# Will this change to a Trainium2 kernel pass its check?

The kernel runs 3 model parts in a row (ditxl, bertb, codegen350) on the 8 cores of one Trainium2 chip. It is written with Tile and Bass and kept as a source tree under src/, which a build step joins into one file. The check builds it, runs it in the instruction-level simulator with the race detector on, and compares the outputs with a reference. The source before the change passes.

## The change

~~~diff
--- a/src/bertb/config.py
+++ b/src/bertb/config.py
@@ -3,11 +3,12 @@
 AUG = 64
 SCALE = 0.125
 EPS = 1e-5
-HC = 24
+HC = 12
+V = 2 * HC
 def pair(rank):
     return rank if rank < 6 else rank - 6
 B_V, B_O, G_A, B_A, B_DOWN, G_M, B_M, B_Q, B_K = 0, 6, 12, 18, 24, 30, 36, 42, 44
-C_GA, C_BA, C_UP, C_DOWN, ROWS = 46, 54, 62, 66, 74
+C_GA, C_BA, C_UP, ROWS = 46, 54, 62, 66
 BROWS, WQKV, WO = 18, 20, 23
-WUP, WDN = (25, 26, 27, 28), (29, 30, 31, 32)
+WUP, WDN = (25, 26), (27, 28)
 
--- a/src/bertb/ff.py
+++ b/src/bertb/ff.py
@@ -1,9 +1,16 @@
+from src.common import exchange
 from src.common.kernel import ACT, ALU
 from src.common.norm_t import Norm, affine, center, copies, mean_pe, scaled, variance
 from src.common.stream import RING
 from src.bertb import config as c
-UP, DOWN, STATS = (4, 5, 6), (7, 0), (4, 5)
-PER = c.HC // 3
+UP, OWN, OTHER, STATS = (4, 5, 6), (0, 4), (7, 5), (6, 7)
+PER = c.V // 3
+FIRST = 4
+def exchange_pair(k):
+    t, s = k.t, k.s
+    exchange.to_pair(k, [
+        (t.b_x1p[:], t.b_x1[:], s.x_pair0, [(s.bo_dve, 12)]), (t.b_shp[:], t.b_sh[:], s.x_pair1, [(s.bs_dve, 1), (s.bu_act, 4)]),
+    ])
 def up(k):
     t, s, pe, act = k.t, k.s, k.pe, k.act
     pe.wait_ge(s.rows_u, 16)
@@ -12,19 +19,20 @@
         if q == 2:
             pe.wait_ge(s.bo_dve, 5)
         for i in range(PER):
-            m = PER * q + i
+            m = (PER * q + i) % c.HC
             pe.matmul(at(q, i), t.b_up[:], t.ident[: c.HC, m : m + 1].to_broadcast([c.HC, c.L]), start=i == 0, stop=False, skip_group_check=True)
+    for n in c.WUP:
+        pe.wait_ge(k.ring[n % RING], 16 * (n // RING + 1))
     for q in range(3):
         for i in range(PER):
-            m = PER * q + i
-            if m % 6 == 0:
-                n = c.WUP[m // 6]
-                w = (t.b_wup0, t.b_wup1, t.b_wup2, t.b_wup3)[m // 6]
-                pe.wait_ge(k.ring[n % RING], 16 * (n // RING + 1))
+            v = PER * q + i
+            m, x = v % c.HC, t.b_x1 if v < c.HC else t.b_x1p
+            if v == c.HC:
+                pe.wait_ge(s.x_pair0, exchange.RECV)
             for j in range(c.KC):
-                if m == 0:
+                if v == 0:
                     pe.wait_ge(s.bo_dve, 7 + j)
-                last = pe.matmul(at(q, i), w[:, j, 128 * (m % 6) : 128 * (m % 6) + 128], t.b_x1[:, j, :], start=False, stop=j == c.KC - 1, skip_group_check=True)
+                last = pe.matmul(at(q, i), t.b_wup[:, j, 128 * m : 128 * m + 128], x[:, j, :], start=False, stop=j == c.KC - 1, skip_group_check=True)
         last.then_inc(s.bu_pe, 1)
         act.wait_ge(s.bu_pe, q + 1)
         act.activation(t.b_hid[:, PER * q : PER * q + PER, :], k.bank(UP[q])[:, : PER * c.L].rearrange("p (m l) -> p m l", l=c.L), ACT.Gelu_apprx_tanh).then_inc(s.bu_act, 1)
@@ -32,31 +40,44 @@
     t, s, dve = k.t, k.s, k.dve
     dve.wait_ge(s.bo_dve, 12)
     dve.tensor_tensor(t.b_xb[:], t.b_x1[:], t.b_cols[:, c.B_DOWN : c.B_DOWN + 6].unsqueeze(2).to_broadcast([128, c.KC, c.L]), ALU.add).then_inc(s.bd_dve, 1)
+def products(k, banks, tokens, chunks, a):
+    t = k.t
+    for f in range(3):
+        out, at = k.bank(banks[a])[:, c.L * f : c.L * f + c.L], 128 * (3 * a + f)
+        for m in chunks:
+            last = k.pe.matmul(out, t.b_wdn[:, m, at : at + 128], t.b_hid[:, c.HC * tokens + m, :], start=m == 0 and f == 0, stop=m == c.HC - 1, skip_group_check=True)
+    return last
 def down(k):
-    t, s, pe, dve = k.t, k.s, k.pe, k.dve
-    for q in range(3):
-        pe.wait_ge(s.bu_act, q + 1)
-        if q == 0:
-            pe.wait_ge(s.up_act, 10)
-        for n in ((0, 1), (2,), (3,))[q]:
-            n = c.WDN[n]
-            pe.wait_ge(k.ring[n % RING], 16 * (n // RING + 1))
-        for f in range(c.KC):
-            out = k.bank(DOWN[f // 3])[:, c.L * (f % 3) : c.L * (f % 3) + c.L]
-            for j in range(PER * q, PER * q + PER):
-                w = (t.b_wdn0, t.b_wdn1, t.b_wdn2, t.b_wdn3)[j // 6]
-                last = pe.matmul(out, w[:, j % 6, 128 * f : 128 * f + 128], t.b_hid[:, j, :], start=j == 0 and f % 3 == 0, stop=j == c.HC - 1, skip_group_check=True)
-            if q == 2 and f % 3 == 2:
-                last.then_inc(s.bd_pe, 1)
+    t, s, pe, act, dve = k.t, k.s, k.pe, k.act, k.dve
+    half = lambda banks, a: k.bank(banks[a])[:, : 3 * c.L].rearrange("p (f l) -> p f l", l=c.L)
+    for n in c.WDN:
+        pe.wait_ge(k.ring[n % RING], 16 * (n // RING + 1))
+    pe.wait_ge(s.up_act, 10)
+    pe.wait_ge(s.bu_act, 1)
+    for a in range(2):
+        products(k, OWN, 0, range(FIRST), a)
+    pe.wait_ge(s.bu_act, 3)
+    for a in range(2):
+        products(k, OTHER, 1, range(c.HC), a).then_inc(s.bd_pe, 1)
+    dve.wait_ge(s.bd_pe, 1)
+    dve.tensor_copy(t.b_sh[:, :3, :], half(OTHER, 0)).then_inc(s.bs_dve, 1)
+    act.wait_ge(s.bd_pe, 2)
+    act.copy(t.b_sh[:, 3:, :], half(OTHER, 1)).then_inc(s.bu_act, 1)
+    for a in range(2):
+        products(k, OWN, 0, range(FIRST, c.HC), a).then_inc(s.bd_pe, 1)
     dve.wait_ge(s.bd_dve, 1)
-    for g in range(2):
-        dve.wait_ge(s.bd_pe, g + 1)
-        f = slice(3 * g, 3 * g + 3)
-        out = k.bank(DOWN[g])[:, : 3 * c.L].rearrange("p (f l) -> p f l", l=c.L)
-        dve.tensor_tensor(t.b_r[:, f, :], out, t.b_xb[:, f, :], ALU.add).then_inc(s.bd_dve, 1)
+    for a in range(2):
+        f = slice(3 * a, 3 * a + 3)
+        dve.wait_ge(s.bd_pe, 3 + a)
+        dve.tensor_tensor(t.b_r[:, f, :], half(OWN, a), t.b_xb[:, f, :], ALU.add).then_inc(s.bs_dve, 1)
+    dve.wait_ge(s.x_pair1, exchange.RECV)
+    for a in range(2):
+        f = slice(3 * a, 3 * a + 3)
+        dve.wait_ge(s.bs_dve, 2 + a)
+        dve.tensor_tensor(t.b_r[:, f, :], t.b_r[:, f, :], t.b_shp[:, f, :], ALU.add).then_inc(s.bd_dve, 1)
 def ln(k):
     t, s = k.t, k.s
-    return Norm(t.b_r[:], t.b_rb[:], t.b_c[:], t.b_sq[:], t.b_rstd[:], t.b_t[:], t.eps5[:], c.D, STATS, (s.bd_pe, s.bd_dve, s.bd_act), {"pe": 2, "dve": 1, "act": 0})
+    return Norm(t.b_r[:], t.b_rb[:], t.b_c[:], t.b_sq[:], t.b_rstd[:], t.b_t[:], t.eps5[:], c.D, STATS, (s.bd_pe, s.bd_dve, s.bd_act), {"pe": 4, "dve": 1, "act": 0})
 def ln_start(k):
     m = ln(k)
     copies(k, m, 2), mean_pe(k, m, 2), center(k, m, 2)
--- a/src/bertb/load.py
+++ b/src/bertb/load.py
@@ -1,13 +1,13 @@
 from src.common.stream import issue, issue_by_rank
 from src.bertb import config as c
-ROW_DMAS = 11
+ROW_DMAS = 10
 def rows(k):
     t, sp = k.t, k.sp
     sp.wait_ge(k.s.su_pool, 9)
     for at, name, n in (
         (c.B_V, "bertb_b_v", 6), (c.B_O, "bertb_b_o", 6), (c.G_A, "bertb_g_a", 6), (c.B_A, "bertb_b_a", 6), (c.B_DOWN, "bertb_b_down", 6),
         (c.G_M, "bertb_g_m", 6), (c.B_M, "bertb_b_m", 6), (c.C_GA, "codegen350_g_a", 8), (c.C_BA, "codegen350_b_a", 8),
-        (c.C_UP, "codegen350_b_up", 4), (c.C_DOWN, "codegen350_b_down", 8),
+        (c.C_UP, "codegen350_b_up", 4),
     ):
         sp.dma_start(t.b_rows[at : at + n, :], k.ins[name].rearrange("(n p) -> n p", p=128)).then_inc(k.s.rows_b, 16)
     sp.dma_start(t.b_up[:], k.ins["bertb_b_up"].rearrange("(n p) -> n p", p=128)).then_inc(k.s.rows_u, 16)
@@ -19,13 +19,11 @@
         return small + [(t.b_wqkv[:, i], g("w_" + n)[:, at].rearrange("(k p) n -> p k n", p=128)) for i, n in enumerate("qkv")]
     issue_by_rank(k, c.BROWS, 5, mine)
     issue(k, c.WO, [(t.b_wo[:], g("w_o").rearrange("(k p) n -> p k n", p=128))])
-def cut(k, i):
-    g = lambda n: k.ins["bertb_" + n].rearrange("(k p) n -> p k n", p=128)
-    t = k.t
-    up, dn = (t.b_wup0, t.b_wup1, t.b_wup2, t.b_wup3)[i], (t.b_wdn0, t.b_wdn1, t.b_wdn2, t.b_wdn3)[i]
-    return (up[:], g("w_up")[:, :, 768 * i : 768 * i + 768]), (dn[:], g("w_down")[:, 6 * i : 6 * i + 6, :])
-def up(k, i):
-    issue(k, c.WUP[i], [cut(k, i)[0]])
-def down(k, i):
-    issue(k, c.WDN[i], [cut(k, i)[1]])
+def ff(k, first, name, tile):
+    w, n = k.ins["bertb_" + name].rearrange("(k p) n -> p k n", p=128), tile.shape[1] // 2
+    issue(k, first, [(tile[:, n * i : n * i + n], w[:, n * i : n * i + n]) for i in range(2)])
+def up(k):
+    ff(k, c.WUP[0], "w_up", k.t.b_wup)
+def down(k):
+    ff(k, c.WDN[0], "w_down", k.t.b_wdn)
 
--- a/src/bertb/plan.py
+++ b/src/bertb/plan.py
@@ -1,24 +1,21 @@
 from concourse import mybir
 from src.common.arena import run
-from src.bertb.config import D, E, FF, HC, KC, L, NT, ROWS, T
+from src.bertb.config import D, E, HC, KC, L, NT, ROWS, T, V
 BF, F32 = mybir.dt.bfloat16, mybir.dt.float32
 def columns(at):
     return run(at, ("b_rows", [ROWS, 128], BF, "load", "qkv"), ("b_cols", [128, ROWS], F32, "qkv", "cout"), ("b_up", [HC, 128], BF, "load", "bup"))
-UP, DN = [128, KC, 768], [128, 6, D]
 def first(at):
     return run(
         at,
         ("b_wqkv", [128, 3, KC, 128], BF, "load", "bqkv"), ("b_wo", [128, KC, D], BF, "load", "boproj"), ("b_pT", [128, 2, NT, T], BF, "battn", "battn"),
-        ("b_wup0", UP, BF, "load", "bup"), ("b_wup1", UP, BF, "load", "bup"),
+        ("b_wup", [128, KC, 128 * HC], BF, "load", "bup"),
     )
 def ff(at):
-    return run(at, ("b_wup2", UP, BF, "oproj", "bup"), ("b_wup3", UP, BF, "oproj", "bup"), ("b_wdn0", DN, BF, "oproj", "bdn"))
-def over_round0(at):
-    return run(at, ("b_wdn3", DN, BF, "bqkv", "bdn"))
-def over_wo(at):
-    return run(at, ("b_wdn1", DN, BF, "upc", "bdn"), ("b_wdn2", DN, BF, "upc", "bdn"), ("b_out", [L, D], BF, "bout", "bout"))
+    return run(at, ("b_wdn", [128, HC, D], BF, "oproj", "bdn"))
+def rows(at):
+    return run(at, ("b_out", [L, D], BF, "bout", "bout"))
 def over_up(at):
-    return run(at, ("b_hid", [128, HC, L], BF, "bup", "bdn"))
+    return run(at, ("b_hid", [128, V, L], BF, "bup", "bdn"))
 def acts(at):
     ch = [128, KC, L]
     return run(
@@ -31,5 +28,6 @@
         ("b_xb", ch, F32, "bqkv", "bdn"), ("b_r", ch, F32, "boproj", "bdn"), ("b_rb", ch, BF, "boproj", "bdn"), ("b_c", ch, BF, "boproj", "bdn"),
         ("b_sq", ch, BF, "boproj", "bdn"), ("b_rstd", [128, L], F32, "boproj", "bdn"), ("b_t", ch, BF, "boproj", "bdn"),
         ("b_x1", ch, BF, "boproj", "bdn"), ("b_y", ch, BF, "bdn", "bout"),
+        ("b_x1p", ch, BF, "boproj", "bdn"), ("b_sh", ch, BF, "bdn", "bdn"), ("b_shp", ch, BF, "boproj", "bdn"),
     )
 
--- a/src/codegen350/config.py
+++ b/src/codegen350/config.py
@@ -5,5 +5,5 @@
 EPS = 1e-5
 PIECE = 24
 GROUP = 8
-KEYS = (34, 35, 24, 33)
+KEYS = (30, 31, 24, 29)
 
--- a/src/codegen350/plan.py
+++ b/src/codegen350/plan.py
@@ -15,14 +15,16 @@
     return run(at, (f"c_k{i}", CACHE, BF, first, "cattn"))
 def received(at):
     return run(at, ("c_ya", [128, 8, XC, 48], BF, "boproj", "cqkv"))
-def values(at, *pieces):
-    return run(at, *((f"c_v{i}", CACHE, BF, "bout", "cattn") for i in pieces))
+def values(at, first, *pieces):
+    return run(at, *((f"c_v{i}", CACHE, BF, first, "cattn") for i in pieces))
 def wo(at):
-    return run(at, ("c_wo", [128, 2, D], BF, "bout", "cout"))
+    return run(at, ("c_wo", [128, 2, D], BF, "battn", "cout"))
 def wqkv(at):
     return run(at, ("c_wqkv", [128, 3, KC, 128], BF, "bup", "cqkv"))
-def weights(at):
-    return run(at, ("c_wup", [128, KC, 512], BF, "bdn", "cattn"), ("c_wdn", [128, 4, D], BF, "bdn", "cout"))
+def wup(at):
+    return run(at, ("c_wup", [128, KC, 512], BF, "oproj", "cattn"))
+def wdn(at):
+    return run(at, ("c_wdn", [128, 4, D], BF, "bout", "cout"))
 def acts(at):
     f, x, h = "bdn", [128, XC, B], [128, B]
     return run(
--- a/src/common/exchange.py
+++ b/src/common/exchange.py
@@ -6,6 +6,16 @@
     k.pool.remote_dma_broadcast_einops(every, mine, sem, sent or k.s.sent, repeat=pattern)
 def scatter(k, every, mine, sem, pattern, sent=None):
     k.pool.remote_dma_broadcast_einops(every, mine, sem, sent or k.s.sent, rearrange=pattern)
+def to_pair(k, sends):
+    for arm in k.pool.switch_core_id(n=128):
+        there = logical_to_physical_core_id(arm.logical ^ 1)
+        mask = get_dma_mask_from_physical(logical_to_physical_core_id(arm.logical), there)
+        assert bin(mask).count("1") == RECV
+        peer = CoreAddress.from_physical(there)
+        for dst, src, sem, waits in sends:
+            for w, n in waits:
+                k.pool.wait_ge(w, n)
+            k.pool.remote_dma(dst, src, sem, k.s.sent_pair, peer.pnc, peer.rid, mask)
 def to_rank0(k, dst_of, src, sem, sent, own):
     for arm in k.pool.switch_core_id(n=128):
         rank = arm.logical % 8
--- a/src/common/sems.py
+++ b/src/common/sems.py
@@ -1,6 +1,6 @@
 from src.common.stream import NAMES as STREAM
 COMMON = (
-    "su_pool su_fix enda got0 end1 got1 end end2 late_q late_u late_f late_v sent sent_h2 sent_ff sent0 own0 sent1 "
+    "su_pool su_fix enda got0 end1 got1 end end2 late_q late_u late_f late_v sent sent_h2 sent_ff sent_pair sent0 own0 sent1 "
     "own1 sent2 own2 at_pe at_max at_row at_exp at_pv at_mix"
 ).split()
 DITXL = (
@@ -11,7 +11,7 @@
 ).split()
 BERTB = (
     "rows_b rows_u bc_pe bc_dve bf_dve x_hand0 x_hand1 bq_pe bq_act bq_dve x_bmix bo_pe bo_dve bo_act bu_pe bu_act "
-    "bd_pe bd_dve bd_act br_pe br_act x_y1_0"
+    "bd_pe bd_dve bd_act bs_dve br_pe br_act x_pair0 x_pair1 x_y1_0"
 ).split()
 CODEGEN350 = (
     "rows_c cr_pe cr_dve ck_pe ck_act ck_dve x_hand_c cl_pe cl_dve cl_act cq_pe cq_dve cq_act cs_pe cs_dve cs_act "
--- a/src/main.py
+++ b/src/main.py
@@ -16,6 +16,7 @@
         spec[layer + "_w_up"] = (None, ALL)
         spec[layer + "_b_up"] = (ALL,)
         spec[layer + "_w_down"] = (ALL, None)
+    spec["bertb_w_up"], spec["bertb_b_up"], spec["bertb_w_down"] = (None, "hbm"), ("hbm",), ("hbm", None)
     spec["codegen350_w_o"] = (ALL, None)
     spec["codegen350_k_past"] = (None, ALL, None, None)
     spec["codegen350_v_past"] = (None, ALL, None, None)
--- a/src/plan.py
+++ b/src/plan.py
@@ -14,31 +14,30 @@
 C_CONSTS, EARLY_AT = c.consts(at)
 EARLY, MIDDLE_AT = d.early(EARLY_AT)
 D_FF, b_ff_at = d.ff(EARLY_AT)
-B_FF, k0_at = b.ff(b_ff_at)
+B_FF, c_wup_at = b.ff(b_ff_at)
+C_WDN, _ = c.wdn(b_ff_at)
+C_WUP, k0_at = c.wup(c_wup_at)
 K0, k0_end = c.key(k0_at, 0, "oproj")
-B_ROUND0, round0_end = b.over_round0(EARLY_AT)
-C_RECEIVED, received_end = c.received(round0_end)
-C_WO, _ = c.wo(EARLY_AT)
-C_WEIGHTS, weights_end = c.weights(b_ff_at)
+V3, _ = c.values(EARLY_AT, "bqkv", 3)
+C_RECEIVED, received_end = c.received(EARLY_AT + 9216)
 MIDDLE, ROWS_AT = d.middle(MIDDLE_AT)
 ff_at = MIDDLE_AT + 20736
-B_OVER_WO, over_wo_end = b.over_wo(MIDDLE_AT)
-V012, _ = c.values(MIDDLE_AT, 0, 1, 2)
-V3, _ = c.values(b_ff_at + 18432, 3)
-C_VALUES = C_RECEIVED + V012 + V3 + C_WO
+V012, v_end = c.values(MIDDLE_AT, "upc", 0, 1, 2)
+B_ROWS, over_wo_end = b.rows(v_end)
 B_OVER_UP, k1_at = b.over_up(ff_at)
 K1, k1_end = c.key(k1_at, 1, "bup")
 ROWS, FIRST_AT = d.rows(ROWS_AT)
 B_ACTS, acts_end = b.acts(ROWS_AT)
+C_WO, _ = c.wo(ROWS_AT)
 B_FIRST, k2_at = b.first(FIRST_AT)
 C_WQKV, _ = c.wqkv(FIRST_AT)
 C_ACTS, c_acts_end = c.acts(FIRST_AT + 13824)
 K2, k3_at = c.key(k2_at, 2, "load")
 K3, end = c.key(k3_at, 3, "load")
-PLAN = CONST + D_COLS + B_COLS + C_CONSTS + EARLY + D_FF + B_FF + C_VALUES + C_WEIGHTS + MIDDLE + B_ROUND0 + B_OVER_WO + B_OVER_UP
-PLAN += C_WQKV + ROWS + B_ACTS + B_FIRST + C_ACTS + K0 + K1 + K2 + K3
+PLAN = CONST + D_COLS + B_COLS + C_CONSTS + EARLY + D_FF + B_FF + C_WDN + C_WUP + V3 + C_RECEIVED + MIDDLE + V012 + B_ROWS + B_OVER_UP
+PLAN += ROWS + B_ACTS + C_WO + B_FIRST + C_WQKV + C_ACTS + K0 + K1 + K2 + K3
 FREE = END - BASE - end
-assert received_end <= EARLY_AT + 2 * 6912 and k0_end <= MIDDLE_AT and weights_end <= k0_at and over_wo_end <= ff_at and k1_end <= ff_at + 10368
+assert received_end <= EARLY_AT + 2 * 6912 and k0_end <= MIDDLE_AT and over_wo_end <= ff_at and k1_end <= ff_at + 10368
 assert c_acts_end <= k2_at and acts_end <= FIRST_AT, (c_acts_end - k2_at, acts_end - FIRST_AT)
 assert FREE >= 0, FREE
 LOADED = {"late_f": {"c_wdn", "c_wo"}, "late_v": {"c_v0", "c_v1", "c_v2", "c_v3"}}
--- a/src/schedule.py
+++ b/src/schedule.py
@@ -73,7 +73,7 @@
     up.late(k, 3, 1, 0, 4)
     boproj.ln_start(k)
     up.late(k, 3, 1, 4)
-    boproj.ln_end(k)
+    boproj.ln_end(k), ff.exchange_pair(k)
     up.late(k, 4, 0)
     k.act.preload_act_table(ACT.Gelu_apprx_tanh)
     up.gelu(k, 1, 2, 3), up.gelu(k, 1, 3, 1), up.gelu(k, 1, 4, 0)
@@ -173,6 +173,7 @@
         k.sp.nop().then_inc(s.end2, 1)
         k.pool.wait_ge(s.sent, 10 * exchange.SENT)
         k.pool.wait_ge(s.sent_h2, 6 * exchange.SENT)
+        k.pool.wait_ge(s.sent_pair, 2 * exchange.SENT)
         k.pool.wait_ge(s.sent_ff, 6 * exchange.SENT)
     store((k.outs[2].rearrange("t (r f) -> t r f", r=8), t.c_y[:]))
 
--- a/src/stream_order.py
+++ b/src/stream_order.py
@@ -9,25 +9,19 @@
     b.first(k)
     b.rows(k)
     g.keys(k, 2)
-    b.up(k, 0), b.up(k, 1)
     g.rows(k)
     wait(s.x_mix0, RECV)
-    wait(s.at_pv, 2)
-    b.up(k, 2), b.up(k, 3)
-    wait(s.x_h2_02, RECV)
-    b.down(k, 0)
+    b.up(k)
     wait(s.x_hand1, RECV)
-    wait(s.op1_pe, 4)
-    b.down(k, 1), b.down(k, 2)
-    wait(s.rd_pe, 3)
-    b.down(k, 3), g.keys(k, 3)
+    b.down(k)
+    g.keys(k, 3)
     wait(s.x_bmix, RECV)
     g.keys(k, 0)
     wait(s.bo_pe, 3)
     g.qkv(k)
     wait(s.up_pe, 10)
     g.keys(k, 1)
-    wait(s.bd_pe, 2)
+    wait(s.op1_pe, 4)
     g.values(k, 0)
     wait(s.x_hand_c, RECV)
     g.ff(k, 0)
~~~

## Review

The start is the hunk of src/schedule.py at line 73, where the diff adds ff.exchange_pair after boproj.ln_end. Which calls follow after that hunk, and where do ff.up, ff.down and the bank users stand in that order?

~~~text
$ cat -n src/schedule.py | sed -n '48,125p'
48	    k.act.preload_act_table(ACT.Gelu_apprx_tanh)
49	    up.up(k, 1), up.up(k, 2)
50	    bqkv.fixed(k)
51	    down.residual(k, 0)
52	    down.down(k, 0, 0, 3), down.send(k, 0, 0)
53	    down.down(k, 0, 3, 6), down.send(k, 0, 1)
54	    down.down(k, 0, 6, 7)
55	    down.total(k, 0, 0), bqkv.hand_over(k, 0)
56	    down.down(k, 0, 7, 8)
57	    down.total(k, 0, 1), bqkv.hand_over(k, 1)
58	    down.down(k, 0, 8, 9), down.send(k, 0, 2)
59	    rot.ranks(k), rot.masks(k), rot.rotation(k, 3)
60	    for m in range(2):
61	        up.late(k, m, m + 1), up.gelu(k, 1, m, m + 1)
62	    k.act.preload_act_table_set("natural_log_exp_and_others")
63	    k.pe.wait_ge(k.s.cr_dve, rot.COLUMNS)
64	def bertb(k):
65	    bqkv.products(k), bqkv.empty(k)
66	    bheads.run(k, lambda: (down.total(k, 0, 2), boproj.residual(k)), lambda: up.late(k, 2, 3, 0, 3), lambda: up.late(k, 2, 3, 3, 6), lambda: up.late(k, 2, 3, 6))
67	    boproj.send_mix(k, 8)
68	    k.pe.wait_ge(k.s.at_mix, 8)
69	    k.pe.wait_ge(k.s.up_act, 7)
70	    keys.turns(k, 0, (6, 7, 2))
71	    boproj.project(k)
72	    keys.turned(k, k.pe, 3)
73	    up.late(k, 3, 1, 0, 4)
74	    boproj.ln_start(k)
75	    up.late(k, 3, 1, 4)
76	    boproj.ln_end(k)
77	    up.late(k, 4, 0)
78	    k.act.preload_act_table(ACT.Gelu_apprx_tanh)
79	    up.gelu(k, 1, 2, 3), up.gelu(k, 1, 3, 1), up.gelu(k, 1, 4, 0)
80	    ff.up(k), ff.residual(k)
81	    k.act.preload_act_table_set("natural_log_exp_and_others")
82	    ff.down(k)
83	    down.down(k, 1, 0, 1)
84	    ff.ln_start(k)
85	    down.down(k, 1, 1, 2)
86	    ff.ln_end(k), rot.zeros(k)
87	    cqkv.hand_over(k)
88	    k.pool.wait_ge(k.s.x_hand_c, exchange.RECV)
89	    down.down(k, 1, 2, 3), down.send(k, 1, 0)
90	    keys.turns(k, 3, (6, 7, 0))
91	    down.down(k, 1, 3, 5)
92	    k.pe.wait_ge(k.s.bd_act, 4)
93	    out.rows(k, 0)
94	    keys.turned(k, k.pe, 6)
95	    down.residual(k, 1)
96	def codegen350(k):
97	    cqkv.ln_start(k)
98	    down.down(k, 1, 5, 6), down.send(k, 1, 1)
99	    cqkv.ln_end(k)
100	    k.pe.wait_ge(k.s.cl_act, 2)
101	    k.pe.wait_ge(k.s.dn_dve, 15)
102	    keys.turns(k, 6, (6, 7, 2))
103	    k.pe.wait_ge(k.s.ro_act, 2)
104	    keys.turned(k, k.pe, 8)
105	    cqkv.products(k)
106	    keys.turns(k, 9, (5, 1, 3))
107	    keys.turned(k, k.pe, 9)
108	    down.down(k, 1, 6, 7)
109	    k.pe.wait_ge(k.s.cq_act, 2)
110	    bout.rows(k, 7)
111	    keys.turned(k, k.pe, 12)
112	    down.down(k, 1, 7, 9), down.send(k, 1, 2)
113	def codegen350_scores(k):
114	    k.act.preload_act_table(ACT.Gelu_apprx_tanh)
115	    k.pe.wait_ge(k.s.dn_dve, 17)
116	    cff.up(k, 0, 2)
117	    keys.turned(k, k.pe, 12)
118	    scores.scores(k)
119	    cff.up(k, 2, 4), cff.gelu(k)
120	    k.act.preload_act_table_set("natural_log_exp_and_others")
121	    k.pe.wait_ge(k.s.cq_dve, 4)
122	    for p in range(3):
123	        down.total(k, 1, p)
124	    out.rows(k, 1)
125	def codegen350_end(k):
~~~

Lines 80-92 show ff.up, ff.residual, ff.down, ff.ln_start, ff.ln_end, then keys.turns(k, 3, (6, 7, 0)) before the wait bd_act 4 at line 92. The diff moves STATS to banks 6 and 7. Hazard one: the bank triple may overwrite statistics. The name keys at line 90 leads here: which waits guard its writes?

~~~text
$ cat -n src/codegen350/keys.py | sed -n '1,50p'
1	from src.common.kernel import BF
2	from src.common.stream import RING
3	from src.codegen350 import config as c
4	GROUPS = c.B // c.GROUP
5	def tile(k, b):
6	    t = k.t
7	    return (t.c_k0, t.c_k1, t.c_k2, t.c_k3)[b // c.PIECE], b % c.PIECE
8	def key_t(k, b):
9	    v, i = tile(k, b)
10	    return v[:, i, :]
11	ORDER = (6, 7, 8, 9, 10, 11, 0, 1, 2, 3, 4, 5)
12	def turn(k, r, bank):
13	    s, pe, engine = k.s, k.pe, (k.act, k.dve)[r % 2]
14	    first = c.GROUP * ORDER[r]
15	    v, i = tile(k, first)
16	    if i == 0:
17	        n = c.KEYS[first // c.PIECE]
18	        pe.wait_ge(k.ring[n % RING], 16 * (n // RING + 1))
19	    ps = k.bank(bank, dt=BF)
20	    for b in range(c.GROUP):
21	        last = pe.transpose(ps[:, 128 * b : 128 * b + 128], v[:, i + b, :], k.t.ident[:])
22	    last.then_inc(s.ck_pe, 1)
23	    engine.wait_ge(s.ck_pe, r + 1)
24	    out, src = v[:, i : i + c.GROUP, :], ps.rearrange("p (b n) -> p b n", n=128)
25	    if engine is k.act:
26	        engine.copy(out, src).then_inc(s.ck_act, 1)
27	    else:
28	        engine.tensor_copy(out, src).then_inc(s.ck_dve, 1)
29	def turns(k, first, banks):
30	    for i, bank in enumerate(banks):
31	        turn(k, first + i, bank)
32	def turned(k, engine, n):
33	    engine.wait_ge(k.s.ck_act, (n + 1) // 2)
34	    engine.wait_ge(k.s.ck_dve, n // 2)
~~~

Lines 12-22 show that turn waits on PE for the key ring alone, and only at i == 0, then transposes into its bank; lines 29-31 add no bank wait. So banks 6, 7 and 0 depend on earlier PE waits. The diff's ff.py imports Norm from src/common/norm_t: which bank of STATS is read by which engine, and what does PE wait for?

~~~text
$ cat -n src/common/norm_t.py | sed -n '1,75p'
1	from src.common.kernel import ACT, ALU
2	class Norm:
3	    def __init__(self, r, rb, c, sq, rstd, t, eps, width, banks, sems, base, sums=None):
4	        self.r, self.rb, self.c, self.sq, self.rstd, self.t, self.eps, self.width = r, rb, c, sq, rstd, t, eps, width
5	        self.banks, self.pe, self.dve, self.act, self.base = banks, *sems, base
6	        self.chunks, self.tokens = r.shape[1], r.shape[2]
7	        self.sums = list(range(self.chunks)) if sums is None else sums
8	def copies(k, m, groups):
9	    n = m.chunks // groups
10	    for g in range(groups):
11	        k.act.wait_ge(m.dve, m.base["dve"] + g + 1)
12	        k.act.copy(m.rb[:, n * g : n * g + n, :], m.r[:, n * g : n * g + n, :]).then_inc(m.act, 1)
13	def mean_pe(k, m, groups):
14	    n = m.chunks // groups
15	    ps = k.bank(m.banks[0])[:, : m.tokens]
16	    for i, j in enumerate(m.sums):
17	        if i < m.chunks and i % n == 0:
18	            k.pe.wait_ge(m.act, m.base["act"] + i // n + 1)
19	        last = k.pe.matmul(ps, k.t.ones[:], m.rb[:, j, :], start=i == 0, stop=i == len(m.sums) - 1)
20	    last.then_inc(m.pe, 1)
21	def center(k, m, groups):
22	    shape = [128, m.chunks, m.tokens]
23	    ps = k.bank(m.banks[0])[:, : m.tokens].unsqueeze(1).to_broadcast(shape)
24	    k.dve.wait_ge(m.pe, m.base["pe"] + 1)
25	    k.dve.wait_ge(m.dve, m.base["dve"] + groups)
26	    k.dve.scalar_tensor_tensor(m.c, ps, 1.0 / m.width, m.r, ALU.mult, ALU.subtract, reverse1=True).then_inc(m.dve, 1)
27	    k.act.wait_ge(m.dve, m.base["dve"] + groups + 1)
28	    k.act.activation(m.sq, m.c, ACT.Square, scale=float(m.width) ** -0.5).then_inc(m.act, 1)
29	def variance(k, m, groups):
30	    ps = k.bank(m.banks[1])[:, : m.tokens]
31	    k.pe.wait_ge(m.act, m.base["act"] + groups + 1)
32	    for i, j in enumerate(m.sums):
33	        last = k.pe.matmul(ps, k.t.ones[:], m.sq[:, j, :], start=i == 0, stop=i == len(m.sums) - 1)
34	    last.then_inc(m.pe, 1)
35	    k.act.wait_ge(m.pe, m.base["pe"] + 2)
36	    k.act.activation(m.rstd, ps, ACT.Ln, bias=m.eps).then_inc(m.act, 1)
37	    k.act.wait_ge(m.act, m.base["act"] + groups + 2)
38	    k.act.activation(m.rstd, m.rstd, ACT.Exp, scale=-0.5).then_inc(m.act, 1)
39	def scaled(k, m, groups):
40	    k.dve.wait_ge(m.act, m.base["act"] + groups + 3)
41	    k.dve.tensor_mul(m.t, m.c, m.rstd.unsqueeze(1).to_broadcast([128, m.chunks, m.tokens])).then_inc(m.dve, 1)
42	def affine(k, m, groups, out, gain, bias, of=None):
43	    k.dve.wait_ge(m.dve, m.base["dve"] + groups + 2)
44	    for j in range(out.shape[1]):
45	        i = j if of is None else of[j]
46	        k.dve.tensor_scalar(out[:, j, :], m.t[:, i, :], gain[:, j : j + 1], bias[:, j : j + 1], ALU.mult, ALU.add).then_inc(m.dve, 1)
~~~

Lines 20-38 answer: bank STATS[1] is read by ACT at Ln (line 36), which increments bd_act to 4 (base 0, two copies, Square, Ln), and PE waits only for 3 at line 31. Line 90 of src/schedule.py transposes into bank 7 before its line 92 wait. Which lines make PE wait on bd_act, bd_dve, dn_dve or bs_dve, or set a fixed bank, in the whole of src/?

~~~text
$ grep -rnE 'pe\.wait_ge\(.*(bd_|bs_dve|dn_|rd_|br_|h2_|cl_)|^[A-Z_, ]*BANKS?|STATS.* = \(|def (down|send|hand_over|zeros|ln_end)\(' src
src/ditxl/down.py:5:BANKS = ((0, 4, 5), (2, 3, 1))
src/ditxl/down.py:6:SUM_BANKS = ((6, 7, 6), (1, 2, 1))
src/ditxl/down.py:7:def down(k, u, first, last_chunk):
src/ditxl/down.py:18:            pe.wait_ge(s.dn_dve, 9 * u + m - 2)
src/ditxl/down.py:27:def send(k, u, p):
src/ditxl/down.py:42:        pe.wait_ge(s.dn_dve, 18)
src/ditxl/down.py:44:        pe.wait_ge(s.rd_dve, 10 * u + 4)
src/ditxl/up.py:5:BANKS = (1, 2, 3, 6, 7)
src/ditxl/up.py:11:        pe.wait_ge(getattr(s, f"x_h2_0{p}"), exchange.RECV)
src/ditxl/up.py:29:            pe.wait_ge(getattr(s, f"x_h2_1{p}"), exchange.RECV)
src/ditxl/qkv.py:4:TILE_BANK = (6, 7, 0, 1, 2, 3)
src/ditxl/qkv.py:5:V_BANK = (4, 5)
src/ditxl/qkv.py:6:TURN_BANK = ((6, 0), (2, 6))
src/ditxl/out.py:4:BANKS = ((4, 5), (1, 2))
src/ditxl/out.py:7:    pe.wait_ge(s.rd_dve, 10 * u + 10)
src/ditxl/oproj.py:8:STATS = ((6, 7), (5, 0))
src/schedule.py:92:    k.pe.wait_ge(k.s.bd_act, 4)
src/schedule.py:100:    k.pe.wait_ge(k.s.cl_act, 2)
src/schedule.py:101:    k.pe.wait_ge(k.s.dn_dve, 15)
src/schedule.py:115:    k.pe.wait_ge(k.s.dn_dve, 17)
src/common/arena.py:4:BANK = 512
src/common/arena.py:5:BANKS = 8
src/bertb/ff.py:5:UP, DOWN, STATS = (4, 5, 6), (7, 0), (4, 5)
src/bertb/ff.py:35:def down(k):
src/bertb/ff.py:63:def ln_end(k):
src/bertb/load.py:29:def down(k, i):
src/bertb/qkv.py:6:BANKS = (0, 4, 5)
src/bertb/qkv.py:26:def hand_over(k, p):
src/bertb/qkv.py:36:    pe.wait_ge(s.dn_dve, 9)
src/bertb/heads.py:6:O_BANKS = (6, 7)
src/bertb/out.py:6:    pe.wait_ge(s.bd_dve, 11)
src/bertb/oproj.py:42:def ln_end(k):
src/codegen350/ff.py:23:    pe.wait_ge(s.cl_dve, 13)
src/codegen350/rot.py:43:def zeros(k):
src/codegen350/qkv.py:5:BANKS = {"q": 4, "k": 6, "v": 7, "qr": 0, "kr": 6}
src/codegen350/qkv.py:6:STATS = (6, 7)
src/codegen350/qkv.py:7:def hand_over(k):
src/codegen350/qkv.py:19:    k.pe.wait_ge(s.cl_dve, 2)
src/codegen350/qkv.py:21:def ln_end(k):
src/codegen350/qkv.py:34:                pe.wait_ge(s.cl_dve, 5 + j)
~~~

The grep lists PE waits; bd_act has its one PE wait outside Norm at src/schedule.py:92, but that pattern would miss waits through other names. src/ditxl/down.py:5 gives banks (2, 3, 1) for unit 1. Between variance and line 90 stands down.down(k, 1, 2, 3): does it wait, at lines 7-45, for anything that follows Ln, and which banks does it write?

~~~text
$ cat -n src/ditxl/down.py | sed -n '1,60p'
1	from src.common import exchange
2	from src.common.kernel import ALU
3	from src.common.stream import RING
4	from src.ditxl import config as c
5	BANKS = ((0, 4, 5), (2, 3, 1))
6	SUM_BANKS = ((6, 7, 6), (1, 2, 1))
7	def down(k, u, first, last_chunk):
8	    t, s, pe, dve = k.t, k.s, k.pe, k.dve
9	    if first == 0:
10	        if u == 0:
11	            for i in (c.WDN, c.WDN + 1):
12	                pe.wait_ge(k.ring[i % RING], 16 * (i // RING + 1))
13	            pe.wait_ge(s.op1_act, 6)
14	        else:
15	            dve.wait_ge(s.sent_ff, 3 * exchange.SENT)
16	    for m in range(first, last_chunk):
17	        if m >= 3:
18	            pe.wait_ge(s.dn_dve, 9 * u + m - 2)
19	        ps = k.bank(BANKS[u][m % 3])[:, :384]
20	        for j, n in enumerate(c.CHUNKS):
21	            if m == 0:
22	                pe.wait_ge(s.up_act, 5 * u + j + 1)
23	            mm = pe.matmul(ps, t.d_wdn[:n, j, 128 * m : 128 * m + 128], t.d_hid[:n, j, :], start=j == 0, stop=j == 4)
24	        mm.then_inc(s.dn_pe, 1)
25	        dve.wait_ge(s.dn_pe, 9 * u + m + 1)
26	        dve.tensor_copy(t.d_part[:, :, m, :], ps.rearrange("p (s l) -> p s l", s=8)).then_inc(s.dn_dve, 1)
27	def send(k, u, p):
28	    t, s, f = k.t, k.s, slice(3 * p, 3 * p + 3)
29	    k.pool.wait_ge(s.dn_dve, 9 * u + 3 * p + 3)
30	    exchange.scatter(k, (t.d_pr0, t.d_pr1)[u][:, :, f, :], t.d_part[:, :, f, :], getattr(s, f"x_ff_{u}{p}"), "R p S m l -> S p R m l", s.sent_ff)
31	def residual(k, u):
32	    t, dve = k.t, k.dve
33	    dve.tensor_tensor(t.d_r[:, u], t.d_r[:, u], t.d_mbd[:].unsqueeze(2).to_broadcast([128, c.KC, c.L]), ALU.add).then_inc(k.s.rd_dve, 1)
34	def total(k, u, p):
35	    t, s, pe, dve = k.t, k.s, k.pe, k.dve
36	    ps = k.bank(SUM_BANKS[u][p])[:, : 3 * c.L]
37	    f = slice(3 * p, 3 * p + 3)
38	    pe.wait_ge(getattr(s, f"x_ff_{u}{p}"), exchange.RECV)
39	    if u == 0:
40	        pe.wait_ge(s.up_act, 5)
41	    else:
42	        pe.wait_ge(s.dn_dve, 18)
43	    if p == 2:
44	        pe.wait_ge(s.rd_dve, 10 * u + 4)
45	    for r in range(8):
46	        mm = pe.matmul(ps, t.ident[:], (t.d_pr0, t.d_pr1)[u][:, r, f, :], start=r == 0, stop=r == 7)
47	    mm.then_inc(s.rd_pe, 1)
48	    dve.wait_ge(s.rd_pe, 3 * u + p + 1)
49	    if p == 0:
50	        dve.wait_ge(s.rd_dve, 10 * u + 1)
51	    for m in range(3):
52	        j = 3 * p + m
53	        dve.scalar_tensor_tensor(t.d_y[:, u, j, :], ps[:, c.L * m : c.L * m + c.L], t.d_mod[:, 3, j : j + 1], t.d_r[:, u, j, :], ALU.mult, ALU.add).then_inc(s.rd_dve, 1)
~~~

The earlier grep places ln_end at src/bertb/ff.py:63, called at src/schedule.py:86 before the turns at line 90. Does ff.ln_end make PE wait for bd_act 4 or more before the transpose into bank 7?

~~~text
$ cat -n src/bertb/ff.py | sed -n '1,72p'
1	from src.common.kernel import ACT, ALU
2	from src.common.norm_t import Norm, affine, center, copies, mean_pe, scaled, variance
3	from src.common.stream import RING
4	from src.bertb import config as c
5	UP, DOWN, STATS = (4, 5, 6), (7, 0), (4, 5)
6	PER = c.HC // 3
7	def up(k):
8	    t, s, pe, act = k.t, k.s, k.pe, k.act
9	    pe.wait_ge(s.rows_u, 16)
10	    at = lambda q, i: k.bank(UP[q])[:, c.L * i : c.L * i + c.L]
11	    for q in range(3):
12	        if q == 2:
13	            pe.wait_ge(s.bo_dve, 5)
14	        for i in range(PER):
15	            m = PER * q + i
16	            pe.matmul(at(q, i), t.b_up[:], t.ident[: c.HC, m : m + 1].to_broadcast([c.HC, c.L]), start=i == 0, stop=False, skip_group_check=True)
17	    for q in range(3):
18	        for i in range(PER):
19	            m = PER * q + i
20	            if m % 6 == 0:
21	                n = c.WUP[m // 6]
22	                w = (t.b_wup0, t.b_wup1, t.b_wup2, t.b_wup3)[m // 6]
23	                pe.wait_ge(k.ring[n % RING], 16 * (n // RING + 1))
24	            for j in range(c.KC):
25	                if m == 0:
26	                    pe.wait_ge(s.bo_dve, 7 + j)
27	                last = pe.matmul(at(q, i), w[:, j, 128 * (m % 6) : 128 * (m % 6) + 128], t.b_x1[:, j, :], start=False, stop=j == c.KC - 1, skip_group_check=True)
28	        last.then_inc(s.bu_pe, 1)
29	        act.wait_ge(s.bu_pe, q + 1)
30	        act.activation(t.b_hid[:, PER * q : PER * q + PER, :], k.bank(UP[q])[:, : PER * c.L].rearrange("p (m l) -> p m l", l=c.L), ACT.Gelu_apprx_tanh).then_inc(s.bu_act, 1)
31	def residual(k):
32	    t, s, dve = k.t, k.s, k.dve
33	    dve.wait_ge(s.bo_dve, 12)
34	    dve.tensor_tensor(t.b_xb[:], t.b_x1[:], t.b_cols[:, c.B_DOWN : c.B_DOWN + 6].unsqueeze(2).to_broadcast([128, c.KC, c.L]), ALU.add).then_inc(s.bd_dve, 1)
35	def down(k):
36	    t, s, pe, dve = k.t, k.s, k.pe, k.dve
37	    for q in range(3):
38	        pe.wait_ge(s.bu_act, q + 1)
39	        if q == 0:
40	            pe.wait_ge(s.up_act, 10)
41	        for n in ((0, 1), (2,), (3,))[q]:
42	            n = c.WDN[n]
43	            pe.wait_ge(k.ring[n % RING], 16 * (n // RING + 1))
44	        for f in range(c.KC):
45	            out = k.bank(DOWN[f // 3])[:, c.L * (f % 3) : c.L * (f % 3) + c.L]
46	            for j in range(PER * q, PER * q + PER):
47	                w = (t.b_wdn0, t.b_wdn1, t.b_wdn2, t.b_wdn3)[j // 6]
48	                last = pe.matmul(out, w[:, j % 6, 128 * f : 128 * f + 128], t.b_hid[:, j, :], start=j == 0 and f % 3 == 0, stop=j == c.HC - 1, skip_group_check=True)
49	            if q == 2 and f % 3 == 2:
50	                last.then_inc(s.bd_pe, 1)
51	    dve.wait_ge(s.bd_dve, 1)
52	    for g in range(2):
53	        dve.wait_ge(s.bd_pe, g + 1)
54	        f = slice(3 * g, 3 * g + 3)
55	        out = k.bank(DOWN[g])[:, : 3 * c.L].rearrange("p (f l) -> p f l", l=c.L)
56	        dve.tensor_tensor(t.b_r[:, f, :], out, t.b_xb[:, f, :], ALU.add).then_inc(s.bd_dve, 1)
57	def ln(k):
58	    t, s = k.t, k.s
59	    return Norm(t.b_r[:], t.b_rb[:], t.b_c[:], t.b_sq[:], t.b_rstd[:], t.b_t[:], t.eps5[:], c.D, STATS, (s.bd_pe, s.bd_dve, s.bd_act), {"pe": 2, "dve": 1, "act": 0})
60	def ln_start(k):
61	    m = ln(k)
62	    copies(k, m, 2), mean_pe(k, m, 2), center(k, m, 2)
63	def ln_end(k):
64	    m, t = ln(k), k.t
65	    variance(k, m, 2), scaled(k, m, 2), affine(k, m, 2, t.b_y[:], t.b_cols[:, c.G_M : c.G_M + 6], t.b_cols[:, c.B_M : c.B_M + 6])
~~~

src/ditxl/down.py:16-23 gives PE no wait for m = 2 and writes bank 1 then; src/bertb/ff.py:63-65 adds no PE wait after variance. Two calls of src/schedule.py:86-87 remain, rot.zeros and cqkv.hand_over (grep: src/codegen350/rot.py:43, qkv.py:7). Does rot.zeros hold a PE wait that covers Ln?

~~~text
$ grep -rnE '\bpe\b|\.pe\.|^def (zeros|hand_over|ln_start|ln_end|products|rotation)|pool\.wait_ge' src/codegen350/rot.py
15:def rotation(k, bank):
16:    t, s, dve, pe = k.t, k.s, k.dve, k.pe
24:    pe.wait_ge(s.cr_dve, 18)
27:        last = pe.matmul(ps[:, i : i + 1], t.c_row[:, i, :], t.c_one[:], start=True, stop=True)
43:def zeros(k):
~~~

The other call is cqkv.hand_over, placed by the earlier grep at src/codegen350/qkv.py:7. Does it put a PE wait, for bd_act 4 or any later event, ahead of the transpose into bank 7 at src/schedule.py:90?

~~~text
$ cat -n src/codegen350/qkv.py | sed -n '1,36p'
1	from src.common import exchange
2	from src.common.kernel import ALU
3	from src.common.norm_t import Norm, affine, center, mean_pe, scaled, variance
4	from src.codegen350 import config as c
5	BANKS = {"q": 4, "k": 6, "v": 7, "qr": 0, "kr": 6}
6	STATS = (6, 7)
7	def hand_over(k):
8	    k.pool.wait_ge(k.s.bd_dve, 11)
9	    exchange.gather(k, k.t.c_ya[:], k.t.b_y[:], k.s.x_hand_c, "R p k l -> S p R k l")
10	def ln(k):
11	    t, s = k.t, k.s
12	    base = {"pe": 0, "dve": 1, "act": -1}
13	    return Norm(t.c_x[:], t.c_x[:], t.c_c[:], t.c_sq[:], t.c_rstd[:], t.c_t[:], t.eps5[:], c.D, STATS, (s.cl_pe, s.cl_dve, s.cl_act), base, c.SUMS)
14	def ln_start(k):
15	    t, s, m = k.t, k.s, ln(k)
16	    k.dve.wait_ge(s.x_hand_c, exchange.RECV)
17	    for i in range(2):
18	        k.dve.tensor_copy(t.c_x[:, :, 48 * i : 48 * i + 48], t.c_ya[:, 6 + i, :, :]).then_inc(s.cl_dve, 1)
19	    k.pe.wait_ge(s.cl_dve, 2)
20	    mean_pe(k, m, 1), center(k, m, 1)
21	def ln_end(k):
22	    t, s, m = k.t, k.s, ln(k)
23	    variance(k, m, 1), scaled(k, m, 1)
24	    affine(k, m, 1, t.c_hT[:], t.b_cols[:, 46:54], t.b_cols[:, 54:62], [j % c.XC for j in range(c.KC)])
25	    k.dve.tensor_scalar(t.c_xm[:], t.c_x[:], t.c_first[:], None, ALU.mult).then_inc(s.cl_dve, 1)
26	def products(k):
27	    t, s, pe, dve, act = k.t, k.s, k.pe, k.dve, k.act
28	    for i, n in enumerate("qkv"):
29	        ps = k.bank(BANKS[n])[:, : c.B]
30	        if i == 0:
31	            pe.wait_ge(s.late_q, 48)
32	        for j in range(c.KC):
33	            if i == 0:
34	                pe.wait_ge(s.cl_dve, 5 + j)
35	            last = pe.matmul(ps, t.c_wqkv[:, i, j, :], t.c_hT[:, j, :], start=j == 0, stop=j == c.KC - 1)
36	        last.then_inc(s.cq_pe, 1)
~~~

A second hazard from the diff: tiles move in src/plan.py, and the peer now writes b_x1p and b_shp by remote DMA. Which placements stand at ROWS_AT, FIRST_AT, EARLY_AT and b_ff_at in the source before the change?

~~~text
$ cat -n src/plan.py | sed -n '1,60p'
1	from concourse import mybir
2	from src.common.arena import BASE, END, run
3	from src.bertb import plan as b
4	from src.codegen350 import plan as c
5	from src.ditxl import plan as d
6	BF, F32 = mybir.dt.bfloat16, mybir.dt.float32
7	f, z = "load", "cout"
8	CONST, at = run(
9	    0,
10	    ("ident", [128, 128], BF, f, z), ("ones", [128, 128], BF, f, z), ("ident_f", [128, 128], F32, f, z), ("eps6", [128, 1], F32, f, z), ("eps5", [128, 1], F32, f, z),
11	)
12	D_COLS, at = d.columns(at)
13	B_COLS, at = b.columns(at)
14	C_CONSTS, EARLY_AT = c.consts(at)
15	EARLY, MIDDLE_AT = d.early(EARLY_AT)
16	D_FF, b_ff_at = d.ff(EARLY_AT)
17	B_FF, k0_at = b.ff(b_ff_at)
18	K0, k0_end = c.key(k0_at, 0, "oproj")
19	B_ROUND0, round0_end = b.over_round0(EARLY_AT)
20	C_RECEIVED, received_end = c.received(round0_end)
21	C_WO, _ = c.wo(EARLY_AT)
22	C_WEIGHTS, weights_end = c.weights(b_ff_at)
23	MIDDLE, ROWS_AT = d.middle(MIDDLE_AT)
24	ff_at = MIDDLE_AT + 20736
25	B_OVER_WO, over_wo_end = b.over_wo(MIDDLE_AT)
26	V012, _ = c.values(MIDDLE_AT, 0, 1, 2)
27	V3, _ = c.values(b_ff_at + 18432, 3)
28	C_VALUES = C_RECEIVED + V012 + V3 + C_WO
29	B_OVER_UP, k1_at = b.over_up(ff_at)
30	K1, k1_end = c.key(k1_at, 1, "bup")
31	ROWS, FIRST_AT = d.rows(ROWS_AT)
32	B_ACTS, acts_end = b.acts(ROWS_AT)
33	B_FIRST, k2_at = b.first(FIRST_AT)
34	C_WQKV, _ = c.wqkv(FIRST_AT)
35	C_ACTS, c_acts_end = c.acts(FIRST_AT + 13824)
36	K2, k3_at = c.key(k2_at, 2, "load")
37	K3, end = c.key(k3_at, 3, "load")
38	PLAN = CONST + D_COLS + B_COLS + C_CONSTS + EARLY + D_FF + B_FF + C_VALUES + C_WEIGHTS + MIDDLE + B_ROUND0 + B_OVER_WO + B_OVER_UP
39	PLAN += C_WQKV + ROWS + B_ACTS + B_FIRST + C_ACTS + K0 + K1 + K2 + K3
40	FREE = END - BASE - end
41	assert received_end <= EARLY_AT + 2 * 6912 and k0_end <= MIDDLE_AT and weights_end <= k0_at and over_wo_end <= ff_at and k1_end <= ff_at + 10368
42	assert c_acts_end <= k2_at and acts_end <= FIRST_AT, (c_acts_end - k2_at, acts_end - FIRST_AT)
43	assert FREE >= 0, FREE
44	LOADED = {"late_f": {"c_wdn", "c_wo"}, "late_v": {"c_v0", "c_v1", "c_v2", "c_v3"}}
45	LATE = LOADED["late_f"] | LOADED["late_v"]
46	NEW = {"c_nmax", "c_mrow", "c_ps", "c_dd", "c_u", "c_mix", "c_part"}
47	SUM = {"c_part", "c_pr", "c_blk", "c_y", "ident"}
48	NOT_FIRST = {"c_sb", "c_hid"}
49	FIRST = {n for n, *_ in PLAN} - LATE - NEW - NOT_FIRST - SUM | {"ident"}
50	SCORES = NOT_FIRST | {"c_k0", "c_k1", "c_k2", "c_k3", "c_qbd", "c_hT", "c_wup", "c_nm", "b_cols", "ident", "d_pr1", "d_mod", "d_r", "d_y", "d_out"}
51	SECOND = NEW | LATE | {"c_sb", "c_nm", "c_p", "c_xm", "c_z", "c_v", "c_hid", "c_hrow", "c_fr", "c_bdn", "ones", "ident"}
~~~

src/codegen350/rot.py:43 starts zeros and the grep shows no PE line after it; src/codegen350/qkv.py:7-9 waits on Pool alone. So no explicit PE wait covers Ln at bank 7. src/plan.py:14-42 gives placements, not yet their tenants. Does Tile order banks itself: how does k.bank define them?

~~~text
$ grep -rnE 'def bank|\.bank = |BANKS?\b.*(arena|alloc|psum|tile)|psum|PSUM|"hbm"|ROW_DMAS|skip_(dep|sync|track)|tile_critical|critical|release\(' src
src/main.py:6:ALL = ("core_a", "core_b", "hbm")
src/main.py:25:    with nc.psum_tensor("banks", [128, 4096], mybir.dt.float32) as psum:
src/main.py:26:        k = Kernel(tc, ins, outs, NAMES, PLAN, psum)
src/ditxl/columns.py:3:from src.ditxl.load import ROW_DMAS
src/ditxl/columns.py:14:    k.pe.wait_ge(s.rows_d, 16 * ROW_DMAS)
src/ditxl/load.py:30:ROW_DMAS = 8
src/schedule.py:144:    first = {(s.enda, 1): used(FIRST) + [k.psum[:]], (s.got0, 1): [k.y0[0][:, :], k.y1[:, :]]}
src/schedule.py:147:    with tc.tile_critical(name="layers", done=first):
src/schedule.py:160:    with tc.tile_critical(name="scores", done={(s.end1, 1): used(SCORES) + [k.psum[:]], (s.got1, 1): [k.y0[1][:, :]]}):
src/schedule.py:167:    with tc.tile_critical(name="codegen350", done={(s.end, 1): used(SECOND) + [k.psum[:]]}):
src/schedule.py:170:    with tc.tile_critical(name="sum", done={(s.end2, 1): used(SUM) + [k.psum[:]]}):
src/common/kernel.py:8:    def __init__(self, tc, ins, outs, sems, plan, psum):
src/common/kernel.py:14:        self.psum = psum
src/common/kernel.py:16:    def bank(self, b, n=1, dt=F32):
src/common/kernel.py:17:        v = self.psum[:, b * BANK : (b + n) * BANK]
src/bertb/load.py:3:ROW_DMAS = 11
src/bertb/qkv.py:5:from src.bertb.load import ROW_DMAS
src/bertb/qkv.py:10:    pe.wait_ge(s.rows_b, 16 * ROW_DMAS)
~~~

From src/plan.py:32 and the diff, c_wo, b_x1p, b_sh and b_shp now lie at or after ROWS_AT among the tiles of b.acts. Which tiles of src/bertb/plan.py hold the first 4096 bytes there (2 x 1024 x 2, the diff's c_wo), and until which phase does each live?

~~~text
$ cat -n src/bertb/plan.py | sed -n '1,36p'
1	from concourse import mybir
2	from src.common.arena import run
3	from src.bertb.config import D, E, FF, HC, KC, L, NT, ROWS, T
4	BF, F32 = mybir.dt.bfloat16, mybir.dt.float32
5	def columns(at):
6	    return run(at, ("b_rows", [ROWS, 128], BF, "load", "qkv"), ("b_cols", [128, ROWS], F32, "qkv", "cout"), ("b_up", [HC, 128], BF, "load", "bup"))
7	UP, DN = [128, KC, 768], [128, 6, D]
8	def first(at):
9	    return run(
10	        at,
11	        ("b_wqkv", [128, 3, KC, 128], BF, "load", "bqkv"), ("b_wo", [128, KC, D], BF, "load", "boproj"), ("b_pT", [128, 2, NT, T], BF, "battn", "battn"),
12	        ("b_wup0", UP, BF, "load", "bup"), ("b_wup1", UP, BF, "load", "bup"),
13	    )
14	def ff(at):
15	    return run(at, ("b_wup2", UP, BF, "oproj", "bup"), ("b_wup3", UP, BF, "oproj", "bup"), ("b_wdn0", DN, BF, "oproj", "bdn"))
16	def over_round0(at):
17	    return run(at, ("b_wdn3", DN, BF, "bqkv", "bdn"))
18	def over_wo(at):
19	    return run(at, ("b_wdn1", DN, BF, "upc", "bdn"), ("b_wdn2", DN, BF, "upc", "bdn"), ("b_out", [L, D], BF, "bout", "bout"))
20	def over_up(at):
21	    return run(at, ("b_hid", [128, HC, L], BF, "bup", "bdn"))
22	def acts(at):
23	    ch = [128, KC, L]
24	    return run(
25	        at,
26	        ("b_xa", [128, 8, KC, L], BF, "upc", "bqkv"),
27	        *((f"b_{n}{h}", [128, T], BF, "upc", "battn") for n in ("qT", "kT") for h in range(2)),
28	        ("b_vT", [128, T], BF, "bqkv", "bqkv"), ("b_vA", [128, NT, 2, E + 1], BF, "upc", "battn"),
29	        ("b_nmax", [128, 2 * NT], BF, "battn", "battn"), ("b_rec", [128, NT, 1], F32, "battn", "battn"),
30	        ("b_mix", [128, NT, 128], BF, "battn", "battn"), ("b_mr", [L, 8, 128], BF, "upc", "boproj"), ("b_mT", ch, BF, "boproj", "boproj"),
31	        ("b_xb", ch, F32, "bqkv", "bdn"), ("b_r", ch, F32, "boproj", "bdn"), ("b_rb", ch, BF, "boproj", "bdn"), ("b_c", ch, BF, "boproj", "bdn"),
32	        ("b_sq", ch, BF, "boproj", "bdn"), ("b_rstd", [128, L], F32, "boproj", "bdn"), ("b_t", ch, BF, "boproj", "bdn"),
33	        ("b_x1", ch, BF, "boproj", "bdn"), ("b_y", ch, BF, "bdn", "bout"),
34	    )
~~~

The diff's hunk on src/stream_order.py drops the waits rd_pe 3 and bd_pe 2 and moves op1_pe 4, while src/plan.py moves c_v3 to EARLY_AT, where b_wdn3 lay, and leaves c_v0 to c_v2 at MIDDLE_AT with the first phase upc in place of bout. Which waits stand before g.values and g.ff on the queue, and what follows them?

~~~text
$ cat -n src/stream_order.py | sed -n '1,50p'
1	from src.bertb import load as b
2	from src.codegen350 import load as g
3	from src.common.exchange import RECV
4	from src.ditxl import load as d
5	def stream(k):
6	    s, wait = k.s, k.sp.wait_ge
7	    d.first(k)
8	    d.second(k)
9	    b.first(k)
10	    b.rows(k)
11	    g.keys(k, 2)
12	    b.up(k, 0), b.up(k, 1)
13	    g.rows(k)
14	    wait(s.x_mix0, RECV)
15	    wait(s.at_pv, 2)
16	    b.up(k, 2), b.up(k, 3)
17	    wait(s.x_h2_02, RECV)
18	    b.down(k, 0)
19	    wait(s.x_hand1, RECV)
20	    wait(s.op1_pe, 4)
21	    b.down(k, 1), b.down(k, 2)
22	    wait(s.rd_pe, 3)
23	    b.down(k, 3), g.keys(k, 3)
24	    wait(s.x_bmix, RECV)
25	    g.keys(k, 0)
26	    wait(s.bo_pe, 3)
27	    g.qkv(k)
28	    wait(s.up_pe, 10)
29	    g.keys(k, 1)
30	    wait(s.bd_pe, 2)
31	    g.values(k, 0)
32	    wait(s.x_hand_c, RECV)
33	    g.ff(k, 0)
34	    for i in range(1, 4):
35	        g.values(k, i)
36	    g.ff(k, 1), g.out(k)
37	    wait(s.late_v, 64)
~~~

The grep answers that banks are slices of one psum_tensor (src/main.py:25, src/common/kernel.py:16-17) and shows four tile_critical blocks (src/schedule.py:147, 160, 167, 170); likely no wait is added per bank within one. b_xa, first in b.acts, ends at bqkv; the queue lines keep x_hand_c before g.ff. Room for b_x1p, b_sh and b_shp, and the tenants they overlie, stay open. Does the run report the unordered bank 7?

## Verdict

1. The change moves the bertb ff STATS from banks (4, 5) to (6, 7); variance now writes bank 7.
2. src/common/norm_t.py:31-36: PE waits for bd_act 3, writes the variance, and ACT reads that bank in Ln, raising bd_act to 4.
3. src/schedule.py:90 then has PE transpose key groups into (6, 7, 0). src/codegen350/keys.py:12-22 waits only for the key ring.
4. Between them, down.down(k, 1, 2, 3) has no PE wait for m = 2 (src/ditxl/down.py:16-23), rot.zeros shows no PE line, and cqkv.hand_over waits on Pool. The wait bd_act 4 at line 92 comes after the transposes. Before the change it guarded out.rows, whose unit 0 uses banks 4 and 5, while banks 7 and 0 were DOWN banks read by DVE in ff.down, which is called ahead of ff.ln_start.
5. Bank 6 is closed: center reads it before Square, which gives bd_act 3. Bank 0 is closed: its DVE read precedes the bd_dve counts that copies awaits, and mean_pe awaits copies.
6. Dropped rd_pe 3: bo_pe 3 likely covers it, since PE runs total(0, 2) before project. Ring numbers 25 to 31 follow the queue order.
7. Open: room for the added tiles, the peer's write over the d.rows tiles, and the hbm pairing; each weighs less.
8. Heaviest: PE's bank 7 write against ACT's Ln read, unordered, so a data race.

Forecast: data race.

## The check

~~~text
tile_stack_ditxl_bertb_codegen350.py: 43 modules, 1892 lines
E   concourse.bass_interp.WorkerRaceCondition: Worker process crashed during simulation: 1 (exit code 1), 2 (exit code 1), 3 (exit code 1), 4 (exit code 1), 5 (exit code 1), 6 (exit code 1), 7 (exit code 1), 8 (exit code 1)
E   Worker 1 raised bass_rust.PsumBankConflict: PSUM bank conflict (core 0): PE WRITE(banks) and the earlier Activation READ(banks) both use PSUM bank 7, partitions 0-31, and nothing orders them: the earlier instruction is Activation instruction #90 and engine PE is only synchronized with Activation instructions through #89. Two engines may not access one 2048-byte PSUM bank within the same 32-partition quadrant at the same time, reads included and whether or not their bytes overlap (here partitions 0-127 on Activation and 0-127 on PE): the bank is one single-ported RAM per partition and the hardware does not arbitrate. On trn2 the NEFF runs to completion and NRT reports TRAINIUM_NC_ERROR_TYPE_PSUM_COLLISION (NRT_EXEC_COMPLETED_WITH_ERR, code 1004), a colliding read can return corrupted data and a colliding Activation or DVE write is mostly dropped; measured for every pairing of a PE write, an Activation read or write and a DVE read or write in one block, clean across quadrants and across banks. Order the two with a semaphore wait, or put them on different banks. (neuron-cc's schedul
E   Prior Instruction I-4788 : ACT Activation wait:S[bd_pe]>=6 out=[dt.float32@timed_kernel/b_rstd_205_set:[[48, 128], [1, 48]]] in=[dt.float32@banks_set+3584:[[4096, 128], [1, 48]], dt.float32@timed_kernel/eps5_98_set:[[1, 128], [1, 1]], 1, 0] func=ActivationFunctionType.Ln  update:S[bd_act]++1 layer=timed_kernel
E   Current Instruction I-4824 :  PE Matmult out=[dt.bfloat16@banks_set+7168:[[8192, 128], [1, 128]]] in=[dt.bfloat16@timed_kernel/ident_94_set:[[128, 128], [1, 128]], dt.bfloat16@timed_kernel/c_k3_247_set+1024:[[3072, 128], [1, 128]]] start_tensor_calc=True stop_tensor_calc=True is_transpose=True tile_size=(128, 128) tile_position=(0, 0)  layer=timed_kernel
E   Prior READ AP: PhysicalAccessPattern(ap=[[4096, 128], [1, 48]], offset=3584, dtype=dt.float32, dynamic_ap_info=None, memref='banks', memsetref='banks_set', shape_register=None, bass_ap=None)
E   Current WRITE AP: PhysicalAccessPattern(ap=[[8192, 128], [1, 128]], offset=7168, dtype=dt.bfloat16, dynamic_ap_info=None, memref='banks', memsetref='banks_set', shape_register=None, bass_ap=None)
E   Prior Instruction Traceback:
E     File "test_sim_stack_ditxl_bertb_codegen350.py", line 1161, in test_tile_stack_ditxl_bertb_codegen350
E       _rtest()
E     File "test_sim_stack_ditxl_bertb_codegen350.py", line 867, in test_tile_stack_ditxl_bertb_codegen350
E       _ret = tile_stack_ditxl_bertb_codegen350_kernel(tc, ins, outs)
E     File "src/main.py:28, in tile_stack_ditxl_bertb_codegen350_kernel
E       schedule__program(k)
E     File "src/schedule.py:151, in schedule__program
E       schedule__bertb(k)
E     File "src/schedule.py:86, in schedule__bertb
E       bertb_ff__ln_end(k), codegen350_rot__zeros(k)
E     File "src/bertb/ff.py:86, in bertb_ff__ln_end
E       common_norm_t__variance(k, m, 2), common_norm_t__scaled(k, m, 2), common_norm_t__affine(k, m, 2, t.b_y[:], t.b_cols[:, bertb_config__G_M : bertb_config__G_M + 6], t.b_cols[:, bertb_config__B_M : bertb_config__B_M + 6])
E     File "src/common/norm_t.py:36, in common_norm_t__variance
E       k.act.activation(m.rstd, ps, common_kernel__ACT.Ln, bias=m.eps).then_inc(m.act, 1)
E   Current Instruction Traceback:
E     File "test_sim_stack_ditxl_bertb_codegen350.py", line 1161, in test_tile_stack_ditxl_bertb_codegen350
E       _rtest()
E     File "test_sim_stack_ditxl_bertb_codegen350.py", line 867, in test_tile_stack_ditxl_bertb_codegen350
E       _ret = tile_stack_ditxl_bertb_codegen350_kernel(tc, ins, outs)
E     File "src/main.py:28, in tile_stack_ditxl_bertb_codegen350_kernel
E       schedule__program(k)
E     File "src/schedule.py:151, in schedule__program
E       schedule__bertb(k)
E     File "src/schedule.py:90, in schedule__bertb
E       codegen350_keys__turns(k, 3, (6, 7, 0))
E     File "src/codegen350/keys.py:31, in codegen350_keys__turns
E       codegen350_keys__turn(k, first + i, bank)
E     File "src/codegen350/keys.py:21, in codegen350_keys__turn
E       last = pe.transpose(ps[:, 128 * b : 128 * b + 128], v[:, i + b, :], k.t.ident[:])
E   (The other workers' errors are in this exception's `raised`, and on stderr.)
1 failed
~~~

## Finding the cause

The run confirms the unordered bank 7: ACT Ln (I-4788) against a PE transpose from src/schedule.py:90. The printed part shows the message of Worker 1 alone. Does check.log show messages of the remaining workers?

~~~text
$ grep -rnE 'raised |PsumBankConflict|PSUM bank conflict|Race' check.log
477:E   concourse.bass_interp.WorkerRaceCondition: Worker process crashed during simulation: 1 (exit code 1), 2 (exit code 1), 3 (exit code 1), 4 (exit code 1), 5 (exit code 1), 6 (exit code 1), 7 (exit code 1), 8 (exit code 1)
478:E   Worker 1 raised bass_rust.PsumBankConflict: PSUM bank conflict (core 0): PE WRITE(banks) and the earlier Activation READ(banks) both use PSUM bank 7, partitions 0-31, and nothing orders them: the earlier instruction is Activation instruction #90 and engine PE is only synchronized with Activation instructions th
~~~

The message sits between variance and line 92 of src/schedule.py, where out.rows(k, 0) follows; the earlier grep gave src/ditxl/out.py:4 banks (4, 5) for unit 0. If the variance returns to bank 5, does out.rows reach banks 4 and 5 only past the wait bd_act 4, and are its writes on PE?

~~~text
$ cat -n src/ditxl/out.py | sed -n '1,28p'
1	from src.common import exchange
2	from src.common.kernel import BF
3	from src.ditxl import config as c
4	BANKS = ((4, 5), (1, 2))
5	def rows(k, u):
6	    t, s, pe, act = k.t, k.s, k.pe, k.act
7	    pe.wait_ge(s.rd_dve, 10 * u + 10)
8	    for i, (b, f0, n) in enumerate(((BANKS[u][0], 0, 5), (BANKS[u][1], 5, 4))):
9	        ps = k.bank(b, dt=BF)[: c.L, :]
10	        for f in range(n):
11	            last = pe.transpose(ps[:, 128 * f : 128 * f + 128], t.d_y[:, u, f0 + f, :], t.ident[:])
12	        last.then_inc(s.ro_pe, 1)
13	        act.wait_ge(s.ro_pe, 2 * u + i + 1)
14	        act.copy(t.d_out[:, u, 128 * f0 : 128 * (f0 + n)], ps[:, : 128 * n]).then_inc(s.ro_act, 1)
15	    k.pool.wait_ge(s.ro_act, 2 * u + 2)
16	    exchange.to_rank0(k, lambda r: k.y0[u][c.L * r : c.L * (r + 1), :], t.d_out[:, u, :], *((s.x_y0_0, s.sent0, s.own0), (s.x_y0_1, s.sent2, s.own2))[u])
~~~

Bank 5 is also OTHER[1] in the diff's ff.py, copied to b_sh by ACT. On the changed file, in which order do the ACT copy, the products and the norm stand, so that PE's variance write to bank 5 follows that read?

~~~text
$ cat -n src/bertb/ff.py | sed -n '1,80p'
1	from src.common import exchange
2	from src.common.kernel import ACT, ALU
3	from src.common.norm_t import Norm, affine, center, copies, mean_pe, scaled, variance
4	from src.common.stream import RING
5	from src.bertb import config as c
6	UP, OWN, OTHER, STATS = (4, 5, 6), (0, 4), (7, 5), (6, 7)
7	PER = c.V // 3
8	FIRST = 4
9	def exchange_pair(k):
10	    t, s = k.t, k.s
11	    exchange.to_pair(k, [
12	        (t.b_x1p[:], t.b_x1[:], s.x_pair0, [(s.bo_dve, 12)]), (t.b_shp[:], t.b_sh[:], s.x_pair1, [(s.bs_dve, 1), (s.bu_act, 4)]),
13	    ])
14	def up(k):
15	    t, s, pe, act = k.t, k.s, k.pe, k.act
16	    pe.wait_ge(s.rows_u, 16)
17	    at = lambda q, i: k.bank(UP[q])[:, c.L * i : c.L * i + c.L]
18	    for q in range(3):
19	        if q == 2:
20	            pe.wait_ge(s.bo_dve, 5)
21	        for i in range(PER):
22	            m = (PER * q + i) % c.HC
23	            pe.matmul(at(q, i), t.b_up[:], t.ident[: c.HC, m : m + 1].to_broadcast([c.HC, c.L]), start=i == 0, stop=False, skip_group_check=True)
24	    for n in c.WUP:
25	        pe.wait_ge(k.ring[n % RING], 16 * (n // RING + 1))
26	    for q in range(3):
27	        for i in range(PER):
28	            v = PER * q + i
29	            m, x = v % c.HC, t.b_x1 if v < c.HC else t.b_x1p
30	            if v == c.HC:
31	                pe.wait_ge(s.x_pair0, exchange.RECV)
32	            for j in range(c.KC):
33	                if v == 0:
34	                    pe.wait_ge(s.bo_dve, 7 + j)
35	                last = pe.matmul(at(q, i), t.b_wup[:, j, 128 * m : 128 * m + 128], x[:, j, :], start=False, stop=j == c.KC - 1, skip_group_check=True)
36	        last.then_inc(s.bu_pe, 1)
37	        act.wait_ge(s.bu_pe, q + 1)
38	        act.activation(t.b_hid[:, PER * q : PER * q + PER, :], k.bank(UP[q])[:, : PER * c.L].rearrange("p (m l) -> p m l", l=c.L), ACT.Gelu_apprx_tanh).then_inc(s.bu_act, 1)
39	def residual(k):
40	    t, s, dve = k.t, k.s, k.dve
41	    dve.wait_ge(s.bo_dve, 12)
42	    dve.tensor_tensor(t.b_xb[:], t.b_x1[:], t.b_cols[:, c.B_DOWN : c.B_DOWN + 6].unsqueeze(2).to_broadcast([128, c.KC, c.L]), ALU.add).then_inc(s.bd_dve, 1)
43	def products(k, banks, tokens, chunks, a):
44	    t = k.t
45	    for f in range(3):
46	        out, at = k.bank(banks[a])[:, c.L * f : c.L * f + c.L], 128 * (3 * a + f)
47	        for m in chunks:
48	            last = k.pe.matmul(out, t.b_wdn[:, m, at : at + 128], t.b_hid[:, c.HC * tokens + m, :], start=m == 0 and f == 0, stop=m == c.HC - 1, skip_group_check=True)
49	    return last
50	def down(k):
51	    t, s, pe, act, dve = k.t, k.s, k.pe, k.act, k.dve
52	    half = lambda banks, a: k.bank(banks[a])[:, : 3 * c.L].rearrange("p (f l) -> p f l", l=c.L)
53	    for n in c.WDN:
54	        pe.wait_ge(k.ring[n % RING], 16 * (n // RING + 1))
55	    pe.wait_ge(s.up_act, 10)
56	    pe.wait_ge(s.bu_act, 1)
57	    for a in range(2):
58	        products(k, OWN, 0, range(FIRST), a)
59	    pe.wait_ge(s.bu_act, 3)
60	    for a in range(2):
61	        products(k, OTHER, 1, range(c.HC), a).then_inc(s.bd_pe, 1)
62	    dve.wait_ge(s.bd_pe, 1)
63	    dve.tensor_copy(t.b_sh[:, :3, :], half(OTHER, 0)).then_inc(s.bs_dve, 1)
64	    act.wait_ge(s.bd_pe, 2)
65	    act.copy(t.b_sh[:, 3:, :], half(OTHER, 1)).then_inc(s.bu_act, 1)
66	    for a in range(2):
67	        products(k, OWN, 0, range(FIRST, c.HC), a).then_inc(s.bd_pe, 1)
68	    dve.wait_ge(s.bd_dve, 1)
69	    for a in range(2):
70	        f = slice(3 * a, 3 * a + 3)
71	        dve.wait_ge(s.bd_pe, 3 + a)
72	        dve.tensor_tensor(t.b_r[:, f, :], half(OWN, a), t.b_xb[:, f, :], ALU.add).then_inc(s.bs_dve, 1)
73	    dve.wait_ge(s.x_pair1, exchange.RECV)
74	    for a in range(2):
75	        f = slice(3 * a, 3 * a + 3)
76	        dve.wait_ge(s.bs_dve, 2 + a)
77	        dve.tensor_tensor(t.b_r[:, f, :], t.b_r[:, f, :], t.b_shp[:, f, :], ALU.add).then_inc(s.bd_dve, 1)
78	def ln(k):
79	    t, s = k.t, k.s
80	    return Norm(t.b_r[:], t.b_rb[:], t.b_c[:], t.b_sq[:], t.b_rstd[:], t.b_t[:], t.eps5[:], c.D, STATS, (s.bd_pe, s.bd_dve, s.bd_act), {"pe": 4, "dve": 1, "act": 0})
~~~

The grep of check.log shows one raised message, that of Worker 1 on core 0, and it names bank 7; the messages of the other workers are not among its lines. src/ditxl/out.py:5-11 shows out.rows writing on PE, in banks 4 and 5 for unit 0, after the bd_act 4 wait of src/schedule.py:92. src/bertb/ff.py:64-65 lets ACT copy bank 5 before the norm. Does variance in bank 5 bring the order back?

The message names the ACT Ln read of bank 7 (src/common/norm_t.py:36) and a PE transpose into bank 7 (src/codegen350/keys.py:21, from src/schedule.py:90), on core 0. The change set STATS to (6, 7) at src/bertb/ff.py:6, so variance uses bank 7. PE has waited only for bd_act 3 (norm_t.py:31); Ln raises it to 4, and PE waits for 4 only at src/schedule.py:92, after turns has written 6, 7 and 0. With variance in bank 5 the turns miss it, and out.rows, which writes 4 and 5 (src/ditxl/out.py:4-11), follows line 92. Bank 5 is free by then: ACT copies OTHER[1] out at ff.py:65, ahead on ACT of the norm's copies and Square, whose bd_act 3 PE awaits.

~~~diff
--- a/src/bertb/ff.py
+++ b/src/bertb/ff.py
@@ -3,7 +3,7 @@
 from src.common.norm_t import Norm, affine, center, copies, mean_pe, scaled, variance
 from src.common.stream import RING
 from src.bertb import config as c
-UP, OWN, OTHER, STATS = (4, 5, 6), (0, 4), (7, 5), (6, 7)
+UP, OWN, OTHER, STATS = (4, 5, 6), (0, 4), (7, 5), (6, 5)
 PER = c.V // 3
 FIRST = 4
 def exchange_pair(k):
~~~

The bank 7 conflict should be gone, since Ln then reads bank 5 and the wait at src/schedule.py:92 precedes the next writer there. The check likely passes; the memory placement under b_x1p and b_shp was not read to the end, so a later failure there remains possible.

~~~text
tile_stack_ditxl_bertb_codegen350.py: 43 modules, 1892 lines
Relative error of output 0 in the simulator: 2.491e-03
Relative error of output 1 in the simulator: 5.730e-03
Relative error of output 2 in the simulator: 7.382e-03
1 passed
~~~

## Why

The change set STATS in src/bertb/ff.py to (6, 7), so ACT's Ln at src/common/norm_t.py:36 read the variance from PSUM bank 7. PE had waited only for bd_act 3 (line 31), while that Ln raises bd_act to 4. PE's wait for 4 stands at src/schedule.py:92, after keys.turns at line 90 transposes into banks 6, 7 and 0. The check stopped with PsumBankConflict on bank 7, naming that Ln and that transpose. With STATS (6, 5) as the single further edit, the check passed.

In these runs the variance failed in bank 7, which keys.turns wrote before the bd_act 4 wait, and held in bank 5, before the change and in the version that passed, where the next PE write, by out.rows, followed that wait.

Read before the verdict: src/schedule.py:48-125, src/codegen350/keys.py:1-50, src/common/norm_t.py:1-75, src/ditxl/down.py:1-60, src/bertb/ff.py:1-72, src/codegen350/qkv.py:1-36, src/plan.py:1-60, src/bertb/plan.py:1-36, src/stream_order.py:1-50.
